# Will this change to a Trainium2 kernel pass its check?

The kernel runs 3 model parts in a row (mamba780, stable3, mt5d) on the 8 cores of one Trainium2 chip. It is written with Tile and Bass and kept as a source tree under src/, which a build step joins into one file. The check builds it, runs it in the instruction-level simulator with the race detector on, and compares the outputs with a reference. The source before the change passes.

## The change

~~~diff
--- a/src/main.py
+++ b/src/main.py
@@ -23,9 +23,5 @@
         for loads in (mamba_plan.small_loads, stable_plan.small_loads):
             for name, pieces in loads(k):
                 k.stream.start(name, pieces, "scalar")
-        consts.make(k)
-        consts.make_late(k)
-        schedule.mamba(k)
-        schedule.stable(k)
-        schedule.mt5(k)
+        schedule.run(k)
 
--- a/src/mamba780/inproj.py
+++ b/src/mamba780/inproj.py
@@ -1,23 +1,28 @@
 from src.common import pe
 from src.common.base import F32, FN, P
-from src.mamba780.config import CC, HEADS, KC, PIECE, T, UC
+from src.mamba780.config import CC, HEADS, KC, PIECE, PIECES, T, UC
 def steps(k):
     ps = k.bank(6, (P, HEADS), F32, "m_ps_dt")
     pe.chain(k, ps[:], [(k["m_ht"][:, c, :], k["m_wdt"][:, c, :]) for c in range(KC)])
     return ps
-def project(k, ps, name, chunks):
-    for c in range(KC):
-        for m in range(chunks):
-            opens = c == 0 and m % 4 == 0
-            weight = k[f"{name}{c // PIECE}"][:, c % PIECE, m * P : (m + 1) * P]
-            k.nc.tensor.matmul(ps[:, m, :], weight, k["m_ht"][:, c, :], start=opens, stop=c == KC - 1, skip_group_check=True)
+class Projection:
+    def __init__(self, k, name, bank, chunks):
+        self.k, self.name, self.chunks = k, name, chunks
+        self.ps = k.bank(bank, (P, chunks, T), F32, "ps_" + name)
+    def add(self, n):
+        k, weight = self.k, self.k[f"{self.name}{n}"]
+        for c in range(PIECE):
+            for m in range(self.chunks):
+                opens = n == 0 and c == 0 and m % 4 == 0
+                closes = n == PIECES - 1 and c == PIECE - 1
+                k.nc.tensor.matmul(self.ps[:, m, :], weight[:, c, m * P : (m + 1) * P], k["m_ht"][:, n * PIECE + c, :], start=opens, stop=closes, skip_group_check=True)
 def channels(k):
-    ps = k.bank(0, (P, UC, T), F32, "m_ps_u")
-    project(k, ps, "m_wu", UC)
-    k.nc.scalar.copy(k["m_ut"][:, :2, 3 : 3 + T], ps[:, :2, :])
-    k.nc.vector.tensor_copy(k["m_ut"][:, 2:, 3 : 3 + T], ps[:, 2:, :])
+    return Projection(k, "m_wu", 0, UC)
 def gate(k):
-    ps = k.bank(2, (P, CC, T), F32, "m_ps_z")
-    project(k, ps, "m_wz", CC)
-    k.nc.scalar.activation(out=k["m_gate"][:], in_=ps[:], func=FN.Silu)
+    return Projection(k, "m_wz", 2, CC)
+def keep_channels(k, u):
+    k.nc.scalar.copy(k["m_ut"][:, 4:, 3 : 3 + T], u.ps[:, 4:, :])
+    k.nc.vector.tensor_copy(k["m_ut"][:, :4, 3 : 3 + T], u.ps[:, :4, :])
+def keep_gate(k, z):
+    k.nc.scalar.activation(out=k["m_gate"][:], in_=z.ps[:], func=FN.Silu)
 
--- a/src/mamba780/norm.py
+++ b/src/mamba780/norm.py
@@ -1,25 +1,27 @@
 from src.common import pe
-from src.common.base import ALU, BF16, F32, FN, P, spread
+from src.common.base import ALU, BF16, F32, P, spread
 from src.common.norms import rms_scale
-from src.mamba780.config import CC, CH, D, EPS, HEADS, KC, T, TAPS, UC
-def vectors(k):
-    nc = k.nc
+from src.mamba780.config import CC, EPS, HEADS, KC, T, TAPS, UC
+def spread_vectors(k):
     ps = k.bank(3, (P, 3 * HEADS), F32, "m_ps_vec")
     pe.chain(k, ps[:], [(k["ones"][:1, :], k["m_small"][:])])
-    nc.vector.tensor_copy(k["m_vec"][:], ps[:])
+    k.nc.vector.tensor_copy(k["m_vec"][:], ps[:])
+def diagonals(k):
+    nc = k.nc
     for half in range(2):
         rows = slice(64 * half, 64 * half + 64)
-        nc.vector.tensor_copy(k["m_scol"][rows, :], k["m_vec"][rows, 2 * HEADS + half :: 2])
-    col = k.bank(7, (P, 2, 512), BF16, "m_ps_col")
+        nc.gpsimd.tensor_copy(k["m_scol"][rows, :], k["m_vec"][rows, 2 * HEADS + half :: 2])
+    col = k.bank(7, (P, UC, TAPS), BF16, "m_ps_tap")
     for m in range(UC):
-        pe.flip(k, col[:, 0, TAPS * m : TAPS * m + TAPS], k["m_taps"][:, m * P : (m + 1) * P])
-    pe.flip(k, col[:, 1, :CC], k["m_go"][:])
-    nc.vector.tensor_copy(k["m_tcol"][:], col[:, 0, : UC * TAPS].rearrange("p (m j) -> p m j", j=TAPS))
-    nc.vector.tensor_copy(k["m_gcol"][:], col[:, 1, :CC])
+        pe.flip(k, col[:, m, :], k["m_taps"][:, m * P : (m + 1) * P])
+    nc.vector.tensor_copy(k["m_tcol"][:], col[:])
     for m in range(UC):
         nc.gpsimd.tensor_tensor(out=k["m_diag"][:, m], in0=spread(k["ident"][:], 1, TAPS), in1=spread(k["m_tcol"][:, m], 2, P), op=ALU.mult)
     nc.gpsimd.tensor_tensor(out=k["m_sdiag"][:], in0=spread(k["ident"][:], 1, CC), in1=spread(k["m_scol"][:], 2, P), op=ALU.mult)
-    nc.gpsimd.memset(k["m_ut"][:, :, :3], 0.0)
+def gain_columns(k):
+    col = k.bank(7, (P, CC), BF16, "m_ps_go")
+    pe.flip(k, col[:], k["m_go"][:])
+    k.nc.vector.tensor_copy(k["m_gcol"][:], col[:])
 def norm(k):
     nc = k.nc
     rms_scale(k, k["m_scale"][:], k["m_x"][:], k["m_junk"][:], EPS)
--- a/src/mamba780/outproj.py
+++ b/src/mamba780/outproj.py
@@ -33,7 +33,7 @@
         nc.vector.bn_stats(out=stat[:, 6 * n : 6 * n + 6], in_=out[:, a:b])
 def hand_over(k, every):
     exchange.gather(k, every[:].bitcast(F32), k["m_out"][FIRST:].bitcast(F32))
-    pe.warm(k, 4, k["m_mg"][:].rearrange("p c t -> p (c t)"), WARM)
+    pe.warm(k, 4, k["m_out"][:, :OUT], 2 * WARM)
 def store(k, every):
     first, out = k["m_first"], k.outs[0].rearrange("p (r n) -> p r n", r=8)
     k.nc.gpsimd.dma_start(out=out[FIRST:], in_=every[:, :, :OUT])
--- a/src/mamba780/plan.py
+++ b/src/mamba780/plan.py
@@ -6,21 +6,21 @@
     ("m_xs", (P, OUT), BF16, "boot", "mamba_out"),
     ("m_small", (1, 3 * HEADS), BF16, "boot", "mamba_in"),
     ("m_ga", (P, KC), BF16, "boot", "mamba_norm"),
-    ("m_go", (CC, P), BF16, "boot", "mamba_in"),
-    ("m_taps", (TAPS, UC * P), BF16, "boot", "mamba_in"),
+    ("m_go", (CC, P), BF16, "boot", "mamba_mix"),
+    ("m_taps", (TAPS, UC * P), BF16, "boot", "mamba_decay"),
     ("m_wdt", (P, KC, HEADS), BF16, "boot", "mamba_in"),
-    *((f"m_wu{n}", (P, PIECE, UC * P), BF16, "boot", "mamba_in") for n in range(PIECES)),
-    *((f"m_wz{n}", (P, PIECE, CH), BF16, "boot", "mamba_in") for n in range(PIECES)),
+    *((f"m_wu{n}", (P, PIECE, UC * P), BF16, "boot", "mamba_decay") for n in range(PIECES)),
+    *((f"m_wz{n}", (P, PIECE, CH), BF16, "boot", "mamba_mix") for n in range(PIECES)),
     ("m_wo", (P, CC, D), BF16, "boot", "mamba_out"),
     ("m_junk", (P, D), BF16, "mamba_norm", "mamba_norm"),
     ("m_xn", (P, D), BF16, "mamba_norm", "mamba_norm"),
     ("m_scale", (P, 1), F32, "mamba_norm", "mamba_norm"),
-    ("m_ht", (P, KC, T), BF16, "mamba_norm", "mamba_in"),
+    ("m_ht", (P, KC, T), BF16, "mamba_norm", "mamba_mix"),
     ("m_vec", (P, 3 * HEADS), F32, "mamba_norm", "mamba_decay"),
     ("m_gcol", (P, CC), F32, "mamba_norm", "mamba_mix"),
-    ("m_tcol", (P, UC, TAPS), BF16, "mamba_norm", "mamba_in"),
+    ("m_tcol", (P, UC, TAPS), BF16, "mamba_norm", "mamba_decay"),
     ("m_diag", (P, UC, TAPS, P), BF16, "mamba_norm", "mamba_conv"),
-    ("m_scol", (P, CC), F32, "mamba_norm", "mamba_in"),
+    ("m_scol", (P, CC), F32, "mamba_norm", "mamba_decay"),
     ("m_sdiag", (P, CC, P), BF16, "mamba_norm", "mamba_mix"),
     ("m_ut", (P, UC, T + 4), BF16, "boot", "mamba_conv"),
     ("m_gate", (P, CC, T), F32, "mamba_in", "mamba_mix"),
@@ -52,10 +52,11 @@
     yield "m_ga", one(i["mamba780_g_a"][:].rearrange("(p c) -> p c", p=P))
     yield "m_wdt", one(i["mamba780_w_dt"][:, :].rearrange("(p c) n -> p c n", p=P))
     yield "m_wz0", one(wz[:, parts[0], :])
+    taps = i["mamba780_taps"]
     for n, part in enumerate(parts):
         yield f"m_wu{n}", [(at[:, :, :CH], wu[:, part, ds(pid * CH, CH)]), (at[:, :, CH:], wu[:, part, 8 * CH :])]
-    taps = i["mamba780_taps"]
-    yield "m_taps", [(at[:, :CH], taps[:, ds(pid * CH, CH)]), (at[:, CH:], taps[:, 8 * CH :])]
+        if n == 0:
+            yield "m_taps", [(at[:, :CH], taps[:, ds(pid * CH, CH)]), (at[:, CH:], taps[:, 8 * CH :])]
     for n, part in enumerate(parts[1:]):
         yield f"m_wz{n + 1}", one(wz[:, part, :])
     yield "m_go", one(i["mamba780_g_o"][:].rearrange("(c p) -> c p", p=P))
--- a/src/schedule.py
+++ b/src/schedule.py
@@ -1,5 +1,5 @@
-from src.common import pe
-from src.common.base import F32, P
+from src.common import consts, pe
+from src.common.base import ENGINE, F32, P
 from src.mamba780 import conv, decay, inproj
 from src.mamba780 import mix as mamba_mix
 from src.mamba780 import norm as mamba_norm
@@ -15,23 +15,32 @@
     "mt5_self", "mt5_cross", "mt5_ffn", "end",
 ]
 def mamba(k):
-    pe.warm(k, 7, k["ones"][:], 36)
+    pe.warm(k, 7, k["ones"][:], 20)
     swap = mamba_out.open_exchange(k)
     k.enter("mamba_norm")
     mamba_norm.norm(k)
     k.enter("mamba_in")
-    dt = inproj.steps(k)
-    mamba_norm.vectors(k)
+    mamba_norm.spread_vectors(k)
+    steps = inproj.steps(k)
+    u, z = inproj.channels(k), inproj.gate(k)
+    z.add(0)
     k.enter("mamba_decay")
-    decay.step_sizes(k, dt)
+    decay.step_sizes(k, steps)
+    u.add(0)
+    mamba_norm.diagonals(k)
     decay.fades(k)
-    inproj.channels(k)
-    inproj.gate(k)
+    u.add(1)
+    u.add(2)
+    inproj.keep_channels(k, u)
     k.enter("mamba_conv")
+    z.add(1)
     conv.conv(k)
     k.enter("mamba_mix")
     mamba_mix.links(k)
     mamba_mix.values(k)
+    z.add(2)
+    inproj.keep_gate(k, z)
+    mamba_norm.gain_columns(k)
     mamba_mix.mix(k)
     k.enter("mamba_out")
     mamba_out.shares(k, swap)
@@ -47,17 +56,28 @@
     k.enter("stable_pairs")
     qkv.query(k)
     values.clear_pad(k)
+    k.enter("stable_t0")
+    first = [scores.products(k, 0, a) for a in range(2)]
+    scores.sums(k, 0, 0, first[0])
+    qkv.key_and_value(k)
+    scores.sums(k, 0, 1, first[1])
+    scores.softmax(k, 0)
     mix = k.bank(7, (P, HEADS * B), F32, "s_ps_mix")
-    for t in range(TILES):
-        k.enter(f"stable_t{t}")
+    for t in range(1, TILES + 1):
+        if t < TILES:
+            k.enter(f"stable_t{t}")
+            first = [scores.products(k, t, 0)]
+        values.weights(k, t - 1)
+        if t < TILES:
+            first.append(scores.products(k, t, 1))
+            for a in range(2):
+                scores.sums(k, t, a, first[a])
+        values.turn(k, t - 1)
+        if t < TILES:
+            scores.softmax(k, t)
+        values.mix(k, t - 1, mix)
         if t == 1:
             mamba_out.store(k, k["s_y0"])
-        s = scores.scores(k, t)
-        if t == 0:
-            qkv.key_and_value(k)
-        scores.softmax(k, t, s)
-        values.weights(k, t)
-        values.mix(k, t, mix)
     values.finish(k, mix)
     k.enter("stable_out")
     stable_out.send(k)
@@ -73,4 +93,11 @@
     cross.run(k)
     k.enter("mt5_ffn")
     ffn.run(k)
+def run(k):
+    with k.tc.manual_schedule(engines={ENGINE.PE, ENGINE.Activation, ENGINE.DVE, ENGINE.Pool}):
+        consts.make(k)
+        consts.make_late(k)
+        mamba(k)
+        stable(k)
+        mt5(k)
 
--- a/src/stable3/norm.py
+++ b/src/stable3/norm.py
@@ -42,7 +42,7 @@
             else:
                 nc.vector.tensor_scalar(out=out, in0=in_, scalar1=gain, scalar2=bias, op0=ALU.mult, op1=ALU.add)
 def plain_row(k):
-    nc, x = k.nc, k["s_x2"]
-    nc.gpsimd.tensor_copy(x[:, :WIDE].rearrange("p (r n) -> p r n", n=OUT), k["s_y0"][:, :, :OUT])
-    nc.gpsimd.tensor_copy(x[:, WIDE:], x[:, : D - WIDE])
+    act, x = k.nc.scalar, k["s_x2"]
+    act.copy(x[:, :WIDE].rearrange("p (r n) -> p r n", n=OUT), k["s_y0"][:, :, :OUT])
+    act.copy(x[:, WIDE:], x[:, : D - WIDE])
 
--- a/src/stable3/plan.py
+++ b/src/stable3/plan.py
@@ -7,9 +7,9 @@
     ("s_g", (2 * KC, P), BF16, "boot", "stable_norm"),
     ("s_turn", (1, 2 * TURN), BF16, "boot", "stable_norm"),
     ("s_wq", (P, KC, CH), BF16, "boot", "stable_pairs"),
-    ("s_wk", (P, KC, CH), BF16, "mamba_hand", "stable_t0"),
+    ("s_wk", (P, KC, CH), BF16, "stable_norm", "stable_t0"),
     ("s_wv", (P, KC, CH), BF16, "stable_norm", "stable_t0"),
-    *((f"s_k{t}{a}", (P, HALF, E), BF16, "stable_norm", f"stable_t{t}") for t in range(TILES) for a in range(2)),
+    *((f"s_k{t}{a}", (P, HALF, E), BF16, ("boot", "mamba_hand")[a] if t == 0 else "stable_norm", f"stable_t{t}") for t in range(TILES) for a in range(2)),
     *((f"s_v{t}{a}", (P, FILLED), BF16, "stable_norm" if t < 2 else "stable_t1", f"stable_t{t}") for t in range(TILES) for a in range(2)),
     ("s_wo", (E, 32, CH), BF16, "stable_t1", "stable_out"),
     ("s_gb", (P, 2, KC), F32, "mamba_norm", "stable_norm"),
@@ -37,13 +37,15 @@
 ]
 def loads(k):
     i = k.ins
-    for n in "qkv":
-        yield f"s_w{n}", [(at[:], i[f"stable3_w_{n}"][:, :].rearrange("(c p) n -> p c n", p=P))]
     past = i["stable3_k_past"].rearrange("b h s e -> (b h) s e").rearrange("(t p) s e -> t p s e", p=P)
     keys = [(f"s_k{t}{a}", [(at[:], past[t, :, a * HALF : (a + 1) * HALF, :])]) for t in range(TILES) for a in range(2)]
+    new = [(f"s_w{n}", [(at[:], i[f"stable3_w_{n}"][:, :].rearrange("(c p) n -> p c n", p=P))]) for n in "qkv"]
     past = i["stable3_v_past"].rearrange("b h (p i) e -> (b h p) (i e)", i=GROUP).rearrange("(o p) n -> p o n", p=P)
     values = [(f"s_v{n // 2}{n % 2}", [(at[:], past[:, n * BLOCK : (n + 1) * BLOCK, :])]) for n in range(2 * TILES)]
-    yield from keys[:4]
+    yield new[0]
+    yield from keys[:2]
+    yield from new[1:]
+    yield from keys[2:4]
     yield from values[:2]
     yield from keys[4:]
     yield from values[2:]
--- a/src/stable3/qkv.py
+++ b/src/stable3/qkv.py
@@ -2,7 +2,7 @@
 from src.common.base import ALU, AX, F32, P, spread
 from src.stable3.config import B, CH, E, HEADS, KC, TILES, TURN
 def project(k, n):
-    ps = k.bank(n + 1, (B, CH), F32, "s_ps_qkv")
+    ps = k.bank((1, 6, 7)[n], (B, CH), F32, "s_ps_qkv")
     pe.chain(k, ps[:], [(k["s_ht"][:, c, :], k["s_w" + "qkv"[n]][:, c, :]) for c in range(KC)])
     k.nc.scalar.copy(k["s_qkv"][:, n, :], ps[:])
 def pairs(k, first, count):
--- a/src/stable3/scores.py
+++ b/src/stable3/scores.py
@@ -1,24 +1,22 @@
 from src.common import pe
 from src.common.base import ALU, AX, F32, FN, P, spread
 from src.stable3.config import E, HALF, RUN, SCALE
-def scores(k, t):
-    nc = k.nc
-    q = spread(k["s_q"][:, t, :], 1, HALF)
-    for a in range(2):
-        prod = k[f"s_prod{a}"]
-        nc.vector.tensor_tensor(out=prod[:], in0=k[f"s_k{t}{a}"][:], in1=q, op=ALU.mult)
-        ps = k.bank(2 * a, (P, 2, 512), F32, "s_ps_s")
-        part = HALF // 2
-        for g in range(2):
-            rows = prod[:, g * part : (g + 1) * part]
-            out = ps[:, g, : part * RUN].rearrange("p (s e) -> p s e", e=RUN)
-            pe.chain(k, out, [(k["ident"][:], rows[:, :, e : e + RUN]) for e in range(0, E, RUN)])
-        sums = k["s_s"][:, t, a * HALF : (a + 1) * HALF].rearrange("p (g s) -> p g s", g=2)
-        nc.vector.tensor_reduce(out=sums, in_=ps[:, :, : part * RUN].rearrange("p g (s e) -> p g s e", e=RUN), axis=AX.X, op=ALU.add)
-    return k["s_s"][:, t, :]
-def softmax(k, t, s):
+def products(k, t, a):
+    prod, part = k[f"s_prod{a}"], HALF // 2
+    k.nc.vector.tensor_tensor(out=prod[:], in0=k[f"s_k{t}{a}"][:], in1=spread(k["s_q"][:, t, :], 1, HALF), op=ALU.mult)
+    ps = k.bank(2 * a, (P, 2, 512), F32, "s_ps_s")
+    for g in range(2):
+        rows = prod[:, g * part : (g + 1) * part]
+        out = ps[:, g, : part * RUN].rearrange("p (s e) -> p s e", e=RUN)
+        pe.chain(k, out, [(k["ident"][:], rows[:, :, e : e + RUN]) for e in range(0, E, RUN)])
+    return ps
+def sums(k, t, a, ps):
+    part = HALF // 2
+    out = k["s_s"][:, t, a * HALF : (a + 1) * HALF].rearrange("p (g s) -> p g s", g=2)
+    k.nc.vector.tensor_reduce(out=out, in_=ps[:, :, : part * RUN].rearrange("p g (s e) -> p g s e", e=RUN), axis=AX.X, op=ALU.add)
+def softmax(k, t):
     nc, soft = k.nc, k["s_soft"][:, t]
-    new = k["s_new"][:, t : t + 1]
+    s, new = k["s_s"][:, t, :], k["s_new"][:, t : t + 1]
     top, shift, total, fresh = (soft[:, n : n + 1] for n in range(4))
     nc.vector.tensor_reduce(out=top, in_=s, axis=AX.X, op=ALU.max)
     nc.vector.tensor_scalar(out=shift, in0=top, scalar1=new, scalar2=-SCALE, op0=ALU.max, op1=ALU.mult)
--- a/src/stable3/values.py
+++ b/src/stable3/values.py
@@ -3,18 +3,17 @@
 from src.stable3.config import BLOCK, E, FILLED, GROUP, HEADS, S
 def weights(k, t):
     nc, soft = k.nc, k["s_soft"][:, t]
-    inverse = soft[:, 4:5]
-    pm = k[f"s_pm{t % 2}"]
-    p = k["s_p"][:, t, :].rearrange("m (p i) -> m i p", i=GROUP)
+    inverse, p = soft[:, 4:5], k["s_p"][:, t, :]
+    nc.vector.tensor_scalar(out=p, in0=p, scalar1=inverse, scalar2=None, op0=ALU.mult)
+    out = k[f"s_pm{t % 2}"][:].rearrange("m i (g p) -> m i g p", g=GROUP)
     mask = spread(spread(k["octet"][:], 1, GROUP), 3, S // GROUP)
-    out = pm[:].rearrange("m i (g p) -> m i g p", g=GROUP)
-    nc.vector.tensor_scalar(out=k["s_p"][:, t, :], in0=k["s_p"][:, t, :], scalar1=inverse, scalar2=None, op0=ALU.mult)
-    nc.vector.tensor_tensor(out=out, in0=spread(p, 2, GROUP), in1=mask, op=ALU.mult)
+    nc.vector.tensor_tensor(out=out, in0=spread(p.rearrange("m (p i) -> m i p", i=GROUP), 2, GROUP), in1=mask, op=ALU.mult)
+    nc.vector.tensor_scalar(out=k["s_vs"][:, t, :E], in0=k["s_vn"][:, t, :], scalar1=soft[:, 3:4], scalar2=inverse, op0=ALU.mult, op1=ALU.mult)
+def turn(k, t):
     ps = k.bank(4 + t % 2, (P, GROUP, P), BF16, "s_ps_pt")
     for i in range(GROUP):
-        pe.flip(k, ps[:, i, :], pm[:, i, :])
-    nc.scalar.copy(k[f"s_pt{t % 2}"][:], ps[:])
-    nc.vector.tensor_scalar(out=k["s_vs"][:, t, :E], in0=k["s_vn"][:, t, :], scalar1=soft[:, 3:4], scalar2=inverse, op0=ALU.mult, op1=ALU.mult)
+        pe.flip(k, ps[:, i, :], k[f"s_pm{t % 2}"][:, i, :])
+    k.nc.scalar.copy(k[f"s_pt{t % 2}"][:], ps[:])
 def mix(k, t, ps):
     pe.chain(k, ps[:, t * P : (t + 1) * P], [(k["s_vs"][:, t, :], k["ident"][:])], first=t == 0, last=False)
     pt = k[f"s_pt{t % 2}"]
~~~

## Review

The diff moves PSUM accumulators: Projection opens bank 0 and bank 2 early in mamba_in and closes them much later, with bank calls for 3, 7 and others between. Which lines of src/ open which PSUM bank, with what shape, and could any of them fall on banks 0 to 3 while the projections are live?

~~~text
$ grep -rnE 'bank\(|pe\.warm\(|def warm|psum' src
src/stable3/norm.py:8:    g = k.bank(6, (P, 2 * KC), BF16, "s_ps_g")
src/stable3/norm.py:11:    ps = k.bank(6, (P, 2 * TURN), F32, "s_ps_turn")
src/stable3/norm.py:34:        ps = k.bank(bank, (P, b - a, B), BF16, "s_ps_ht")
src/stable3/values.py:13:    ps = k.bank(4 + t % 2, (P, GROUP, P), BF16, "s_ps_pt")
src/stable3/outproj.py:8:    ps = k.bank(0, (B, CH), F32, "s_ps_out")
src/stable3/scores.py:10:        ps = k.bank(2 * a, (P, 2, 512), F32, "s_ps_s")
src/stable3/qkv.py:5:    ps = k.bank(n + 1, (B, CH), F32, "s_ps_qkv")
src/stable3/qkv.py:9:    ps = k.bank(4, (P, TILES, 512), F32, "s_ps_pair")
src/mamba780/mix.py:5:    ps = k.bank(7, (P, T), F32, "m_ps_link")
src/mamba780/mix.py:9:    ps = k.bank(3, (P, CC, P), BF16, "m_ps_val")
src/mamba780/mix.py:17:    ps = k.bank(6, (P, CC, T), F32, "m_ps_mix")
src/mamba780/mix.py:26:    ss = k.bank(7, (P, 1), F32, "m_ps_ss")
src/mamba780/norm.py:7:    ps = k.bank(3, (P, 3 * HEADS), F32, "m_ps_vec")
src/mamba780/norm.py:13:    col = k.bank(7, (P, 2, 512), BF16, "m_ps_col")
src/mamba780/norm.py:29:        ps = k.bank(4 + half, (P, KC // 2, T), BF16, "m_ps_ht")
src/mamba780/inproj.py:5:    ps = k.bank(6, (P, HEADS), F32, "m_ps_dt")
src/mamba780/inproj.py:15:    ps = k.bank(0, (P, UC, T), F32, "m_ps_u")
src/mamba780/inproj.py:20:    ps = k.bank(2, (P, CC, T), F32, "m_ps_z")
src/mamba780/decay.py:17:    run = k.bank(6, (P, HEADS), F32, "m_ps_run")
src/mamba780/decay.py:20:    ps = k.bank(4, (P, HEADS, T), F32, "m_ps_fade")
src/mamba780/conv.py:5:    ps = k.bank(0, (P, UC, T), F32, "m_ps_conv")
src/mamba780/outproj.py:15:        ps = k.bank(n, (T, PAIR), F32, "m_ps_share")
src/mamba780/outproj.py:22:    pe.warm(k, 4, k["m_mg"][:].rearrange("p c t -> p (c t)"), WARM)
src/mamba780/outproj.py:27:    ps = k.bank(0, (T, OUT), F32, "m_ps_out")
src/mamba780/outproj.py:36:    pe.warm(k, 4, k["m_mg"][:].rearrange("p c t -> p (c t)"), WARM)
src/schedule.py:18:    pe.warm(k, 7, k["ones"][:], 36)
src/schedule.py:50:    mix = k.bank(7, (P, HEADS * B), F32, "s_ps_mix")
src/common/arena.py:40:        self.psum = stack.enter_context(self.tc.psum_pool(name="banks", bufs=1))
src/common/arena.py:46:    def bank(self, first, shape, dtype, name):
src/common/arena.py:49:        return self.psum.tile(list(shape), dtype, name=f"{name}_{n}", offset=first * BANK)
src/common/pe.py:6:def warm(k, bank, view, n):
src/common/pe.py:7:    ps = k.bank(bank, (P, view.shape[-1]), F32, "warm")
src/common/kernel.py:9:    def bank(self, *args):
src/common/kernel.py:10:        return self.arena.bank(*args)
src/mt5d/selfattn.py:14:    v = k.bank(2, (T, CH), F32, "t_ps_v")
src/mt5d/selfattn.py:17:    s = k.bank(3, (T, HEADS, T), F32, "t_ps_s")
src/mt5d/selfattn.py:21:    pt = k.bank(4, (T, HEADS, T), BF16, "t_ps_pt")
src/mt5d/selfattn.py:22:    mix = k.bank(5, (P, 2, T), F32, "t_ps_mix")
src/mt5d/norm.py:10:    ps = k.bank(7, (P, KC, T), BF16, "t_ps_ht")
src/mt5d/cross.py:11:    mix = k.bank(5, (P, 2, T), F32, "t_ps_cmix")
(49 lines in all)
~~~

The grep showed m_ps_u in bank 0 (inproj.py:15) and m_ps_conv also in bank 0 (conv.py:5), m_ps_z in bank 2, m_ps_vec and m_ps_val in bank 3; 9 of 49 lines stayed hidden. The diff also deletes the memset of m_ut columns 0 to 2. Which lines of src/ write or read m_ut, and does another clear remain?

~~~text
$ grep -rnE 'm_ut|memset|make_late|m_ps_u|m_gate|m_scol|m_tcol' src
src/main.py:27:        consts.make_late(k)
src/stable3/values.py:28:    k.nc.gpsimd.memset(k["s_vs"][:, :, E:], 0.0)
src/mamba780/mix.py:23:    nc.vector.tensor_tensor(out=k["m_y"][:], in0=ps[:], in1=k["m_gate"][:], op=ALU.mult)
src/mamba780/norm.py:12:        nc.vector.tensor_copy(k["m_scol"][rows, :], k["m_vec"][rows, 2 * HEADS + half :: 2])
src/mamba780/norm.py:17:    nc.vector.tensor_copy(k["m_tcol"][:], col[:, 0, : UC * TAPS].rearrange("p (m j) -> p m j", j=TAPS))
src/mamba780/norm.py:20:        nc.gpsimd.tensor_tensor(out=k["m_diag"][:, m], in0=spread(k["ident"][:], 1, TAPS), in1=spread(k["m_tcol"][:, m], 2, P), op=ALU.mult)
src/mamba780/norm.py:21:    nc.gpsimd.tensor_tensor(out=k["m_sdiag"][:], in0=spread(k["ident"][:], 1, CC), in1=spread(k["m_scol"][:], 2, P), op=ALU.mult)
src/mamba780/norm.py:22:    nc.gpsimd.memset(k["m_ut"][:, :, :3], 0.0)
src/mamba780/inproj.py:15:    ps = k.bank(0, (P, UC, T), F32, "m_ps_u")
src/mamba780/inproj.py:17:    k.nc.scalar.copy(k["m_ut"][:, :2, 3 : 3 + T], ps[:, :2, :])
src/mamba780/inproj.py:18:    k.nc.vector.tensor_copy(k["m_ut"][:, 2:, 3 : 3 + T], ps[:, 2:, :])
src/mamba780/inproj.py:22:    k.nc.scalar.activation(out=k["m_gate"][:], in_=ps[:], func=FN.Silu)
src/mamba780/plan.py:21:    ("m_tcol", (P, UC, TAPS), BF16, "mamba_norm", "mamba_in"),
src/mamba780/plan.py:23:    ("m_scol", (P, CC), F32, "mamba_norm", "mamba_in"),
src/mamba780/plan.py:25:    ("m_ut", (P, UC, T + 4), BF16, "boot", "mamba_conv"),
src/mamba780/plan.py:26:    ("m_gate", (P, CC, T), F32, "mamba_in", "mamba_mix"),
src/mamba780/conv.py:7:        pe.chain(k, ps[:, m, :], [(k["m_diag"][:, m, j, :], k["m_ut"][:, m, j : j + T]) for j in range(TAPS)])
src/common/consts.py:14:    k.nc.gpsimd.memset(out, keep)
src/common/consts.py:18:    k.nc.gpsimd.memset(k["ones"][:], 1.0)
src/common/consts.py:20:        k.nc.gpsimd.memset(k["eps"][:, n : n + 1], value)
src/common/consts.py:24:def make_late(k):
src/mt5d/memory.py:6:    k.nc.gpsimd.memset(k["t_mix"][:], 0.0)
~~~

The complete memset list shows norm.py:22 as the sole memset naming m_ut, so its deletion may leave columns 0 to 2 unwritten; consts.py:14 clears an argument not identified yet. From conv.py:7, which columns of m_ut does the convolution read per tap, and which bank does it open?

~~~text
$ cat -n src/mamba780/conv.py | sed -n '1,40p'
1	from src.common import pe
2	from src.common.base import F32, FN, P
3	from src.mamba780.config import T, TAPS, UC
4	def conv(k):
5	    ps = k.bank(0, (P, UC, T), F32, "m_ps_conv")
6	    for m in range(UC):
7	        pe.chain(k, ps[:, m, :], [(k["m_diag"][:, m, j, :], k["m_ut"][:, m, j : j + T]) for j in range(TAPS)])
8	    k.nc.scalar.activation(out=k["m_us"][:, 3:, :], in_=ps[:, 3:, :], func=FN.Silu)
9	    k.nc.scalar.activation(out=k["m_us"][:, :3, :], in_=ps[:, :3, :], func=FN.Silu)
~~~

conv.py:7 reads m_ut from column j on for tap j, and conv.py:5 opens the convolution's accumulator from bank 0. The memset list printed consts.py:14 with an unnamed destination and consts.py:24 with make_late, which the diff moves into schedule.run. Which tiles do these functions write, and is m_ut among them?

~~~text
$ cat -n src/common/consts.py | sed -n '1,50p'
1	from src.common.base import ALU, AX, BF16, F32, P
2	ROWS = [
3	    ("ident", (P, P), BF16, "boot", "end"),
4	    ("eps", (P, 2), F32, "boot", "end"),
5	    ("ones", (P, P), BF16, "boot", "end"),
6	    ("upto", (P, P), F32, "boot", "mamba_decay"),
7	    ("future", (P, P), BF16, "boot", "mamba_decay"),
8	    ("pick", (96, 3, 4, P), BF16, "boot", "stable_pairs"),
9	    ("octet", (P, 8), BF16, "boot", "stable_t2"),
10	    ("causal", (96, 96), F32, "boot", "mt5_self"),
11	]
12	NEVER = -1.0e30
13	def where(k, out, pattern, base, step, compare, keep, fill):
14	    k.nc.gpsimd.memset(out, keep)
15	    k.nc.gpsimd.affine_select(out=out, in_=out, pattern=pattern, base=base, channel_multiplier=step, compare_op=compare, fill=fill)
16	def make(k):
17	    where(k, k["ident"][:], [[-1, P]], 0, 1, ALU.not_equal, 0.0, 1.0)
18	    k.nc.gpsimd.memset(k["ones"][:], 1.0)
19	    for n, value in enumerate((1e-5, 1e-6)):
20	        k.nc.gpsimd.memset(k["eps"][:, n : n + 1], value)
21	    k.nc.scalar.preload_act_table_set("natural_log_exp_and_others")
22	    where(k, k["upto"][:], [[1, P]], 0, -1, ALU.is_ge, 1.0, 0.0)
23	    where(k, k["future"][:], [[1, P]], 0, -1, ALU.is_ge, 0.0, NEVER)
24	def make_late(k):
25	    where(k, k["pick"][:], [[-P, 3], [1, 4], [-1, P]], 0, 4, ALU.not_equal, 0.0, 1.0)
26	    k.nc.vector.tensor_reduce(out=k["octet"][:], in_=k["ident"][:].rearrange("p (o g) -> p g o", g=8), axis=AX.X, op=ALU.max)
27	    where(k, k["causal"][:], [[-1, 96]], 0, 1, ALU.is_ge, 0.0, NEVER)
~~~

conv.py:7 reads m_ut[:, m, j : j + T] for every tap, so taps below 3 reach columns 0 to 2, which keep_channels never writes; consts.py:14-27 write ident, ones, eps, upto, future, pick, octet and causal, not m_ut. Does arena.py, which the bank grep named, clear SBUF or place tiles so that another writer supplies those columns?

~~~text
$ cat -n src/common/arena.py | sed -n '1,60p'
1	from src.common.base import P, WORD
2	SBUF_BYTES = 212_800
3	ALIGN = 64
4	BANK = 2048
5	BANKS = 8
6	def width(shape, dtype):
7	    n = WORD[dtype]
8	    for s in shape[1:]:
9	        n *= s
10	    return n
11	class Arena:
12	    def __init__(self, tc, stages, rows):
13	        self.tc, self.order = tc, {s: i for i, s in enumerate(stages)}
14	        self.rows = {r[0]: r for r in rows}
15	        assert len(self.rows) == len(rows), "a tile name is used twice"
16	        self.offset = self._place(rows)
17	        self.tiles, self.counts = {}, {}
18	    def _life(self, row):
19	        a, b = self.order[row[3]], self.order[row[4]]
20	        assert a <= b, row
21	        return a, b
22	    def _place(self, rows):
23	        offset, placed = {}, []
24	        for row in sorted(rows, key=lambda r: (-width(r[1], r[2]), self._life(r)[0])):
25	            size = -(-width(row[1], row[2]) // ALIGN) * ALIGN
26	            a, b = self._life(row)
27	            taken = sorted((o, o + s) for o, s, c, d in placed if a <= d and c <= b)
28	            at = 0
29	            for lo, hi in taken:
30	                if at + size <= lo:
31	                    break
32	                at = max(at, hi)
33	            assert at + size <= SBUF_BYTES, f"no room for {row[0]}: {at + size} bytes"
34	            offset[row[0]] = at
35	            placed.append((at, size, a, b))
36	        self.used = max(o + s for o, s, _, _ in placed)
37	        return offset
38	    def open(self, stack):
39	        self.sbuf = stack.enter_context(self.tc.sbuf_pool(name="arena", bufs=1))
40	        self.psum = stack.enter_context(self.tc.psum_pool(name="banks", bufs=1))
41	    def __getitem__(self, name):
42	        if name not in self.tiles:
43	            _, shape, dtype, _, _ = self.rows[name]
44	            self.tiles[name] = self.sbuf.tile(list(shape), dtype, name=name, offset=self.offset[name])
45	        return self.tiles[name]
46	    def bank(self, first, shape, dtype, name):
47	        n = self.counts[name] = self.counts.get(name, 0) + 1
48	        assert first * BANK + width(shape, dtype) <= BANKS * BANK and shape[0] <= P
49	        return self.psum.tile(list(shape), dtype, name=f"{name}_{n}", offset=first * BANK)
~~~

arena.py lines 24-45 place tiles by stage spans and hand out pool slots; nothing in lines 1-49 clears memory, so no writer of m_ut columns 0 to 2 appeared. How do the libraries treat a read of an unwritten tile part: does the build stop, does the simulator flag it, or is memory zero at the start?

~~~text
$ grep -rnE 'uninit|unwritten|never.written|not written|before.*(written|write)|without.*writ|nan_fill|poison' lib/concourse
(library or docs, not printed)
~~~

The hits show part of an answer: timeline_sim.py 176 carries an option for uninitialized-read checking, on by default there, and 287 names it. Which code enforces that option, and does the Tile build have its own refusal?

~~~text
$ grep -rnE 'check_uninitialized_reads|[Uu]ninitiali[sz]ed|no writer|has no producer|read.*no prior write' lib/concourse
(library or docs, not printed)
~~~

bass_interp_rust.pyi 453, 465 and 1131 give the interpreter an uninitialized-read check that is on by default; no Tile refusal for unwritten reads matched. The hand_over hunk now warms bank 4 from m_out, a slice of which is also passed to exchange.gather. Does outproj.py write every part of m_out[:, :OUT] before that read?

~~~text
$ cat -n src/mamba780/outproj.py | sed -n '1,50p'
1	from src.common import exchange, pe
2	from src.common.base import ALU, AX, F32, spread
3	from src.common.norms import inverse_root
4	from src.common.order import load_table
5	from src.mamba780.config import CC, D, EPS, INNER, OUT, PARTS, T
6	from src.stable3.config import FIRST
7	PAIR = 2 * OUT
8	WARM = 20
9	def open_exchange(k):
10	    return exchange.Exchange(k, k["m_all"][:].bitcast(F32), exchange.SWAP)
11	def shares(k, swap):
12	    nc, part = k.nc, k["m_part"]
13	    nc.gpsimd.tensor_copy(part[:].bitcast(F32)[:, :, OUT // 2 :], spread(k["m_ss"][:], 1, 8))
14	    for n in range(D // PAIR):
15	        ps = k.bank(n, (T, PAIR), F32, "m_ps_share")
16	        pe.chain(k, ps[:], [(k["m_mg"][:, c, :], k["m_wo"][:, c, n * PAIR : (n + 1) * PAIR]) for c in range(CC)])
17	        copy = nc.vector.tensor_copy if n % 2 else nc.scalar.copy
18	        last = copy(part[:, 2 * n : 2 * n + 2, :OUT], ps[:].rearrange("t (j n) -> t j n", j=2))
19	        if n == 2:
20	            load_table(k, last, table="natural_log_exp_and_others")
21	    swap.send(part[:].bitcast(F32))
22	    pe.warm(k, 4, k["m_mg"][:].rearrange("p c t -> p (c t)"), WARM)
23	def project(k):
24	    nc, every, total = k.nc, k["m_all"], k["m_rms"][:]
25	    k.stream.hold(nc.vector.tensor_reduce(out=total, in_=every[:].bitcast(F32)[:, :, OUT // 2], axis=AX.X, op=ALU.add))
26	    inverse_root(k, total, total, 1.0 / INNER, EPS)
27	    ps = k.bank(0, (T, OUT), F32, "m_ps_out")
28	    pe.chain(k, ps[:], [(k["ident"][:], every[:, r, :OUT]) for r in range(8)])
29	    out = k["m_out"]
30	    nc.vector.scalar_tensor_tensor(out=out[:, :OUT], in0=ps[:], scalar=total, in1=k["m_xs"][:], op0=ALU.mult, op1=ALU.add)
31	    stat = out[:, OUT:].bitcast(F32)
32	    for n, (a, b) in enumerate(PARTS):
33	        nc.vector.bn_stats(out=stat[:, 6 * n : 6 * n + 6], in_=out[:, a:b])
34	def hand_over(k, every):
35	    exchange.gather(k, every[:].bitcast(F32), k["m_out"][FIRST:].bitcast(F32))
36	    pe.warm(k, 4, k["m_mg"][:].rearrange("p c t -> p (c t)"), WARM)
37	def store(k, every):
38	    first, out = k["m_first"], k.outs[0].rearrange("p (r n) -> p r n", r=8)
39	    k.nc.gpsimd.dma_start(out=out[FIRST:], in_=every[:, :, :OUT])
40	    exchange.gather(k, first[:], k["m_out"][:FIRST, :OUT])
41	    k.nc.gpsimd.dma_start(out=out[:FIRST], in_=first[:])
~~~

outproj.py:30 writes m_out[:, :OUT] on the vector engine before hand_over, so the new warm reads written data; the gather call itself stays as it was. main.py in the diff starts loads with k.stream.start, and schedule.run adds manual_schedule. Where is the stream defined?

~~~text
$ grep -rnE 'stream|manual_schedule|def enter|small_loads|add_dep|priority' src
src/main.py:6:from src.common.stream import Stream
src/main.py:21:        k.stream = Stream(k, [mamba_plan.loads(k), stable_plan.loads(k), mt5_plan.loads(k)])
src/main.py:23:        for loads in (mamba_plan.small_loads, stable_plan.small_loads):
src/main.py:25:                k.stream.start(name, pieces, "scalar")
src/stable3/norm.py:22:    k.stream.hold(nc.vector.tensor_copy(parts, sent))
src/stable3/plan.py:51:def small_loads(k):
src/mamba780/plan.py:64:def small_loads(k):
src/mamba780/outproj.py:25:    k.stream.hold(nc.vector.tensor_reduce(out=total, in_=every[:].bitcast(F32)[:, :, OUT // 2], axis=AX.X, op=ALU.add))
src/common/kernel.py:4:        self.index, self.stream = {}, None
src/common/kernel.py:5:    def enter(self, stage):
src/common/kernel.py:6:        self.stream.reach(stage)
~~~

The list shows Stream imported from src/common/stream.py, constructed at main.py:21, and driven by enter at kernel.py:5-6 and hold at two places. The diff reorders the loads and moves the first stages of s_k00 and s_k01 to boot and mamba_hand. At which stage does each load start, and on which queue?

~~~text
$ cat -n src/common/stream.py | sed -n '1,60p'
1	from src.common.order import follow
2	PIECE = 1280
3	RING = 14
4	LOADED = 16
5	class Stream:
6	    def __init__(self, k, lists):
7	        self.k, self.waiting = k, [load for loads in lists for load in loads]
8	        self.ring = [k.tc.alloc_semaphore(f"load_{n}") for n in range(RING)]
9	        self.turn, self.held = 0, None
10	    def hold(self, arrived):
11	        self.held = arrived
12	    def start(self, name, pieces, queue="sync"):
13	        k, sem = self.k, self.ring[self.turn % RING]
14	        self.turn += 1
15	        tile = k[name]
16	        piece = PIECE if name.startswith("s_") else None
17	        with k.tc.tile_critical(name=f"load_{name}", done={(sem, LOADED * len(pieces)): [tile[:]]}) as section:
18	            for index, source in pieces:
19	                getattr(k.nc, queue).dma_start(out=tile[index], in_=source, max_dma_last_dim=piece).then_inc(sem, LOADED)
20	        if self.held is not None:
21	            follow(k, section, self.held.ins, "bulk load after a gather")
22	    def reach(self, stage):
23	        order, rows = self.k.arena.order, self.k.arena.rows
24	        now = [load for load in self.waiting if order[rows[load[0]][3]] <= order[stage]]
25	        self.waiting = [load for load in self.waiting if order[rows[load[0]][3]] > order[stage]]
26	        for load in now:
27	            self.start(*load)
~~~

stream.py:22-27 starts each load when its first stage is entered, rotating over 14 semaphores; whether a reused semaphore waits for its earlier load is not shown there. A load into m_ut could still supply columns 0 to 2. Do the loads and small_loads of mamba780/plan.py yield m_ut, and which stage spans stand for m_us, m_out and m_mg?

~~~text
$ cat -n src/mamba780/plan.py | sed -n '1,76p'
1	from src.common.base import BF16, F32, P, at, ds
2	from src.mamba780.config import CC, CH, D, HEADS, KC, OUT, PACK, PIECE, PIECES, SLOT, T, TAPS, UC
3	from src.stable3.config import FIRST
4	ROWS = [
5	    ("m_x", (P, D), BF16, "boot", "mamba_norm"),
6	    ("m_xs", (P, OUT), BF16, "boot", "mamba_out"),
7	    ("m_small", (1, 3 * HEADS), BF16, "boot", "mamba_in"),
8	    ("m_ga", (P, KC), BF16, "boot", "mamba_norm"),
9	    ("m_go", (CC, P), BF16, "boot", "mamba_in"),
10	    ("m_taps", (TAPS, UC * P), BF16, "boot", "mamba_in"),
11	    ("m_wdt", (P, KC, HEADS), BF16, "boot", "mamba_in"),
12	    *((f"m_wu{n}", (P, PIECE, UC * P), BF16, "boot", "mamba_in") for n in range(PIECES)),
13	    *((f"m_wz{n}", (P, PIECE, CH), BF16, "boot", "mamba_in") for n in range(PIECES)),
14	    ("m_wo", (P, CC, D), BF16, "boot", "mamba_out"),
15	    ("m_junk", (P, D), BF16, "mamba_norm", "mamba_norm"),
16	    ("m_xn", (P, D), BF16, "mamba_norm", "mamba_norm"),
17	    ("m_scale", (P, 1), F32, "mamba_norm", "mamba_norm"),
18	    ("m_ht", (P, KC, T), BF16, "mamba_norm", "mamba_in"),
19	    ("m_vec", (P, 3 * HEADS), F32, "mamba_norm", "mamba_decay"),
20	    ("m_gcol", (P, CC), F32, "mamba_norm", "mamba_mix"),
21	    ("m_tcol", (P, UC, TAPS), BF16, "mamba_norm", "mamba_in"),
22	    ("m_diag", (P, UC, TAPS, P), BF16, "mamba_norm", "mamba_conv"),
23	    ("m_scol", (P, CC), F32, "mamba_norm", "mamba_in"),
24	    ("m_sdiag", (P, CC, P), BF16, "mamba_norm", "mamba_mix"),
25	    ("m_ut", (P, UC, T + 4), BF16, "boot", "mamba_conv"),
26	    ("m_gate", (P, CC, T), F32, "mamba_in", "mamba_mix"),
27	    ("m_step", (P, 4, HEADS), F32, "mamba_decay", "mamba_mix"),
28	    ("m_dta", (P, HEADS), F32, "mamba_decay", "mamba_decay"),
29	    ("m_nrun", (P, HEADS), F32, "mamba_decay", "mamba_decay"),
30	    ("m_fade", (P, HEADS, T), BF16, "mamba_decay", "mamba_mix"),
31	    ("m_us", (P, UC, T), BF16, "mamba_conv", "mamba_mix"),
32	    ("m_link", (P, HEADS, T), BF16, "mamba_mix", "mamba_mix"),
33	    ("m_vdt", (P, CH), BF16, "mamba_mix", "mamba_mix"),
34	    ("m_y", (P, CC, T), F32, "mamba_mix", "mamba_mix"),
35	    ("m_sq", (P, CC, T), BF16, "mamba_mix", "mamba_mix"),
36	    ("m_mg", (P, CC, T), BF16, "mamba_mix", "mamba_hand"),
37	    ("m_ss", (P, 1), F32, "mamba_mix", "mamba_out"),
38	    ("m_part", (P, 8, PACK), BF16, "mamba_out", "mamba_out"),
39	    ("m_all", (P, 8, PACK), BF16, "boot", "mamba_out"),
40	    ("m_rms", (P, 1), F32, "mamba_out", "mamba_out"),
41	    ("m_out", (P, SLOT), BF16, "mamba_out", "stable_t1"),
42	    ("m_first", (FIRST, 8, OUT), BF16, "stable_t1", "stable_t1"),
43	]
44	def loads(k):
45	    i, pid = k.ins, k.pid("sync")
46	    def one(source):
47	        return [(at[:], source)]
48	    wu = i["mamba780_w_u"].rearrange("(p c) n -> p c n", p=P)
49	    wz = i["mamba780_w_z"].rearrange("(p c) n -> p c n", p=P)
50	    parts = [slice(n * PIECE, (n + 1) * PIECE) for n in range(PIECES)]
51	    yield "m_x", one(i["mamba780_x"][:, :])
52	    yield "m_ga", one(i["mamba780_g_a"][:].rearrange("(p c) -> p c", p=P))
53	    yield "m_wdt", one(i["mamba780_w_dt"][:, :].rearrange("(p c) n -> p c n", p=P))
54	    yield "m_wz0", one(wz[:, parts[0], :])
55	    for n, part in enumerate(parts):
56	        yield f"m_wu{n}", [(at[:, :, :CH], wu[:, part, ds(pid * CH, CH)]), (at[:, :, CH:], wu[:, part, 8 * CH :])]
57	    taps = i["mamba780_taps"]
58	    yield "m_taps", [(at[:, :CH], taps[:, ds(pid * CH, CH)]), (at[:, CH:], taps[:, 8 * CH :])]
59	    for n, part in enumerate(parts[1:]):
60	        yield f"m_wz{n + 1}", one(wz[:, part, :])
61	    yield "m_go", one(i["mamba780_g_o"][:].rearrange("(c p) -> c p", p=P))
62	    yield "m_wo", one(i["mamba780_w_o"][:, :].rearrange("(c p) n -> p c n", p=P))
63	    yield "m_xs", one(i["mamba780_x"][:, ds(pid * OUT, OUT)])
64	def small_loads(k):
65	    names = ("dt_bias", "a_log", "skip")
66	    yield "m_small", [(at[:, n * HEADS : (n + 1) * HEADS], k.ins[f"mamba780_{name}"][:].unsqueeze(0)) for n, name in enumerate(names)]
~~~

plan.py:51-66 yield no m_ut, in the old loads or the hunk, so no load fills columns 0 to 2. The decision left is whether the build or the simulator stops first. How do the docs describe reads of tiles without a write, the fixed order under manual_schedule, and the reuse of a done semaphore in tile_critical?

~~~text
$ grep -rnE 'manual_schedule|[Uu]ninit|never written|unwritten|not been written|done=|DeadlockE|cycle of' docs
(library or docs, not printed)
~~~

The docs hits showed that manual_schedule fixes the issue order of the engines given to it while Tile keeps the waits for data, and that done= values count from a section's entry, so sections may share a semaphore; they named no build refusal for unwritten tile reads. Does the check stop at the convolution's read of m_ut columns 0 to 2?

## Verdict

1. The change rearranges the Mamba projections, loads and attention, fixes four engines' order, and deletes norm.py:22, the memset of m_ut[:, :, :3].
2. Before, that gpsimd memset wrote columns 0 to 2, and inproj.py:17-18 wrote columns 3 to T + 2. The new keep_channels again starts at column 3.
3. conv.py:7 is unchanged and reads m_ut[:, m, j : j + T], so tap j = 0 reads columns 0 to 2. The m_ut and memset grep, consts.py:13-27, and plan.py:51-66 with its hunk show no other writer. Arena lines 1-49 clear nothing. The interpreter's uninitialized-read check is on by default. This risk weighs most and likely fires: bad read at the convolution.
4. m_ps_u and m_ps_conv share bank 0. In the new order keep_channels precedes conv, and manual_schedule retains data waits according to 02-tile.md:184. m_ps_z starts in bank 2, and the Mamba bank calls printed before its keep_gate use other starting banks.
5. hand_over warms from m_out[:, :OUT], written at outproj.py:30, within its life to stable_t1.
6. Load semaphores: done= counts start at section entry (02-tile.md:147), which closes sharing of the ring.
7. Still open: SBUF capacity with the longer lives, and a cycle from the fixed order through the delayed store. Both weigh less than step 3.

Forecast: bad read.

## The check

~~~text
tile_stack_mamba780_stable3_mt5d.py: 34 modules, 1066 lines
E   concourse.bass_interp.WorkerFailure: Worker process crashed during simulation: 1 (exit code 1), 2 (exit code 1), 3 (exit code 1), 4 (exit code 1), 5 (exit code 1), 6 (exit code 1), 7 (exit code 1), 8 (exit code 1)
E   Worker 1 raised RuntimeError: Attempt to read data for sbuf tensor m_ut_426 (id: 46) accessed memory that's partially uninitialized [len(self.mem_ids) = 150]
E   caused by RuntimeError: in instruction I-442: OpDebugInfo(OpDebugInfoData { op_name: None, tensorizer_id: None, filename: Some("tile_stack_mamba780_stable3_mt5d.py"), lineno: Some(192), bass_funcname: Some("common_pe__chain"), kernel_name: Some("test_tile_stack_mamba780_stable3_mt5d:timed_kernel"), 
E   (The other workers' errors are in this exception's `raised`, and on stderr.)
1 failed
~~~

## Finding the cause

The run answered the question: worker 1 stopped because a read of m_ut met partially uninitialized memory, in an instruction built by common_pe__chain. Line 192 belongs to the joined file. In the changed norm.py, what stands in spread_vectors and diagonals, and where does the Pool engine have a place for the clear ahead of conv?

~~~text
$ cat -n src/mamba780/norm.py | sed -n '1,45p'
1	from src.common import pe
2	from src.common.base import ALU, BF16, F32, P, spread
3	from src.common.norms import rms_scale
4	from src.mamba780.config import CC, EPS, HEADS, KC, T, TAPS, UC
5	def spread_vectors(k):
6	    ps = k.bank(3, (P, 3 * HEADS), F32, "m_ps_vec")
7	    pe.chain(k, ps[:], [(k["ones"][:1, :], k["m_small"][:])])
8	    k.nc.vector.tensor_copy(k["m_vec"][:], ps[:])
9	def diagonals(k):
10	    nc = k.nc
11	    for half in range(2):
12	        rows = slice(64 * half, 64 * half + 64)
13	        nc.gpsimd.tensor_copy(k["m_scol"][rows, :], k["m_vec"][rows, 2 * HEADS + half :: 2])
14	    col = k.bank(7, (P, UC, TAPS), BF16, "m_ps_tap")
15	    for m in range(UC):
16	        pe.flip(k, col[:, m, :], k["m_taps"][:, m * P : (m + 1) * P])
17	    nc.vector.tensor_copy(k["m_tcol"][:], col[:])
18	    for m in range(UC):
19	        nc.gpsimd.tensor_tensor(out=k["m_diag"][:, m], in0=spread(k["ident"][:], 1, TAPS), in1=spread(k["m_tcol"][:, m], 2, P), op=ALU.mult)
20	    nc.gpsimd.tensor_tensor(out=k["m_sdiag"][:], in0=spread(k["ident"][:], 1, CC), in1=spread(k["m_scol"][:], 2, P), op=ALU.mult)
21	def gain_columns(k):
22	    col = k.bank(7, (P, CC), BF16, "m_ps_go")
23	    pe.flip(k, col[:], k["m_go"][:])
24	    k.nc.vector.tensor_copy(k["m_gcol"][:], col[:])
25	def norm(k):
26	    nc = k.nc
27	    rms_scale(k, k["m_scale"][:], k["m_x"][:], k["m_junk"][:], EPS)
28	    nc.vector.tensor_scalar(out=k["m_xn"][:], in0=k["m_x"][:], scalar1=k["m_scale"][:], scalar2=None, op0=ALU.mult)
29	    xn = k["m_xn"][:].rearrange("t (p c) -> t c p", c=KC)
30	    for half in range(2):
31	        ps = k.bank(4 + half, (P, KC // 2, T), BF16, "m_ps_ht")
32	        a = half * KC // 2
33	        for c in range(KC // 2):
34	            pe.flip(k, ps[:, c, :], xn[:, a + c, :])
35	        g = k["m_ga"][:, a : a + KC // 2]
36	        nc.vector.tensor_tensor(out=k["m_ht"][:, a : a + KC // 2, :], in0=ps[:], in1=spread(g, 2, T), op=ALU.mult)
~~~

norm.py:9-20 hold diagonals without any clear of m_ut, and Pool writes m_scol, m_diag and m_sdiag there; spread_vectors ends at line 8 with no Pool work. Does check.log give the source stack or operand range for instruction I-442, so that the read in conv.py:7 and its tap can be confirmed?

~~~text
$ grep -rnE 'm_ut|I-442|RaceCondition|SemaphoreRace|conv' check.log
17:RuntimeError: in instruction I-442: OpDebugInfo(OpDebugInfoData { op_name: None, tensorizer_id: None, filename: Some("tile_stack_mamba780_stable3_mt5d.py"), lineno: Some(192), bass_funcname: Some("common_pe__chain"), kernel_name: Some("test_tile_stack_mamba780_stable3_mt5d:timed_ke
33:RuntimeError: Attempt to read data for sbuf tensor m_ut_426 (id: 46) accessed memory that's partially uninitialized [len(self.mem_ids) = 150]
35:RuntimeError: in instruction I-442: OpDebugInfo(OpDebugInfoData { op_name: None, tensorizer_id: None, filename: Some("tile_stack_mamba780_stable3_mt5d.py"), lineno: Some(192), bass_funcname: Some("common_pe__chain"), kernel_name: Some("test_tile_stack_mamba780_stable3_mt5d:timed_ke
51:RuntimeError: Attempt to read data for sbuf tensor m_ut_426 (id: 46) accessed memory that's partially uninitialized [len(self.mem_ids) = 150]
53:RuntimeError: in instruction I-442: OpDebugInfo(OpDebugInfoData { op_name: None, tensorizer_id: None, filename: Some("tile_stack_mamba780_stable3_mt5d.py"), lineno: Some(192), bass_funcname: Some("common_pe__chain"), kernel_name: Some("test_tile_stack_mamba780_stable3_mt5d:timed_ke
69:RuntimeError: Attempt to read data for sbuf tensor m_ut_426 (id: 46) accessed memory that's partially uninitialized [len(self.mem_ids) = 150]
71:RuntimeError: in instruction I-442: OpDebugInfo(OpDebugInfoData { op_name: None, tensorizer_id: None, filename: Some("tile_stack_mamba780_stable3_mt5d.py"), lineno: Some(192), bass_funcname: Some("common_pe__chain"), kernel_name: Some("test_tile_stack_mamba780_stable3_mt5d:timed_ke
87:RuntimeError: Attempt to read data for sbuf tensor m_ut_426 (id: 46) accessed memory that's partially uninitialized [len(self.mem_ids) = 150]
89:RuntimeError: in instruction I-442: OpDebugInfo(OpDebugInfoData { op_name: None, tensorizer_id: None, filename: Some("tile_stack_mamba780_stable3_mt5d.py"), lineno: Some(192), bass_funcname: Some("common_pe__chain"), kernel_name: Some("test_tile_stack_mamba780_stable3_mt5d:timed_ke
105:RuntimeError: Attempt to read data for sbuf tensor m_ut_426 (id: 46) accessed memory that's partially uninitialized [len(self.mem_ids) = 150]
107:RuntimeError: in instruction I-442: OpDebugInfo(OpDebugInfoData { op_name: None, tensorizer_id: None, filename: Some("tile_stack_mamba780_stable3_mt5d.py"), lineno: Some(192), bass_funcname: Some("common_pe__chain"), kernel_name: Some("test_tile_stack_mamba780_stable3_mt5d:timed_k
123:RuntimeError: Attempt to read data for sbuf tensor m_ut_426 (id: 46) accessed memory that's partially uninitialized [len(self.mem_ids) = 150]
[cut]
~~~

The printed lines of check.log show the same error, I-442 built by common_pe__chain reading partially uninitialized m_ut, and no operand range or tap. Can a restored Pool clear of columns 0 to 2, written in spread_vectors ahead of diagonals, cure the read while the rest of the change stays?

The message names a read of m_ut, partially uninitialized, in an instruction I-442 that common_pe__chain built; in src/ the one read of m_ut is the pe.chain in conv.py:7. It reads m_ut[:, m, j : j + T] for each tap j, so tap 0 starts at column 0. keep_channels in the change writes columns 3 to T + 2. Columns 0 to 2, the causal padding, had been set to zero by the gpsimd memset of m_ut[:, :, :3] at old norm.py:22. The change splits vectors into spread_vectors, diagonals and gain_columns and deletes that line without placing it elsewhere. The load lists in mamba780/plan.py do not fill m_ut either, so the convolution meets the unwritten columns.

~~~diff
--- a/src/mamba780/norm.py
+++ b/src/mamba780/norm.py
@@ -6,6 +6,7 @@
     ps = k.bank(3, (P, 3 * HEADS), F32, "m_ps_vec")
     pe.chain(k, ps[:], [(k["ones"][:1, :], k["m_small"][:])])
     k.nc.vector.tensor_copy(k["m_vec"][:], ps[:])
+    k.nc.gpsimd.memset(k["m_ut"][:, :, :3], 0.0)
 def diagonals(k):
     nc = k.nc
     for half in range(2):
~~~

The kernel likely builds and passes: Pool clears columns 0 to 2 before the diagonals, Tile makes the convolution wait for that write, and the zero padding gives the reference values. SBUF room and scheduling were already accepted by the build that ran.

~~~text
tile_stack_mamba780_stable3_mt5d.py: 34 modules, 1067 lines
Relative error of output 0 in the simulator: 4.145e-03
Relative error of output 1 in the simulator: 5.260e-03
Relative error of output 2 in the simulator: 8.105e-03
1 passed
~~~

## Why

The change splits vectors in src/mamba780/norm.py into spread_vectors, diagonals and gain_columns and drops its gpsimd memset of m_ut[:, :, :3]. keep_channels in inproj.py writes m_ut from column 3 on, while conv.py:7 reads m_ut[:, m, j : j + T], which for tap 0 starts at column 0. The changed kernel stopped at I-442, built by common_pe__chain, on a partially uninitialized read of m_ut; the printed message shows no columns or tap. Putting only that memset back, at the end of spread_vectors, made the check pass, which isolates the missing clear as the cause. In these runs the convolution's read of m_ut held where the memset of columns 0 to 2 and the copies from column 3 on were both called before it, and failed where the memset was missing.

Read before the verdict: src/mamba780/conv.py:1-40, src/common/consts.py:1-50, src/common/arena.py:1-60, src/mamba780/outproj.py:1-50, src/common/stream.py:1-60, src/mamba780/plan.py:1-76.
